# Will this change to a Trainium2 kernel pass its check?

The kernel runs 3 model parts in a row (swinl, fnetl, tinyllama) on the 8 cores of one Trainium2 chip. It is written with Tile and Bass and kept as a source tree under src/, which a build step joins into one file. The check builds it, runs it in the instruction-level simulator with the race detector on, and compares the outputs with a reference. The source before the change passes.

## The change

~~~diff
--- a/src/common/exchange.py
+++ b/src/common/exchange.py
@@ -29,4 +29,6 @@
         self._send(name, out, mine, None, rearrange="R (S p) n -> S (R p) n")
     def slices(self, name, mine):
         self._send(name, self.kn[name][:], mine, None, rearrange="R p S f -> S p R f")
+    def columns(self, name, mine):
+        self._send(name, self.kn[name][:], mine, None, repeat="R p j f -> S p j R f")
 
--- a/src/common/newton.py
+++ b/src/common/newton.py
@@ -11,4 +11,11 @@
         nc.vector.scalar_tensor_tensor(t, y, x, y, ALU.mult, ALU.mult)
         nc.vector.tensor_scalar(t, t, -0.5, 1.5, ALU.mult, ALU.add)
         nc.vector.tensor_tensor(y, y, t, ALU.mult)
+def wide(nc, y, x, t):
+    guess(nc, y, x)
+    for _ in range(3):
+        nc.vector.tensor_tensor(t, y, y, ALU.mult)
+        nc.vector.tensor_tensor(t, t, x, ALU.mult)
+        nc.vector.tensor_scalar(t, t, -0.5, 1.5, ALU.mult, ALU.add)
+        nc.vector.tensor_tensor(y, y, t, ALU.mult)
 
--- a/src/common/stream.py
+++ b/src/common/stream.py
@@ -6,13 +6,14 @@
         self.sems = [kn.tc.alloc_semaphore(f"stream{i}") for i in range(RING)]
         self.scratch = kn.nc.dram_tensor("stream_gate", [16, 2], mybir.dt.bfloat16)
         self.gates = 0
-    def issue(self, loads):
+    def issue(self, loads, queue=None):
+        queue = queue or self.kn.nc.sync
         for tile, parts, *more in loads:
             sem = self.sems[self.count % RING]
             self.count += 1
             with self.kn.tc.tile_critical(done={(sem, 16 * len(parts)): [tile[:], *more]}):
                 for out, src in parts:
-                    self.kn.nc.sync.dma_start(out=out, in_=src).then_inc(sem, 16)
+                    queue.dma_start(out=out, in_=src).then_inc(sem, 16)
     def gate(self, tile):
         self.kn.nc.sync.dma_start(out=self.scratch[self.gates : self.gates + 1, :], in_=tile[0:1, 0:2])
         self.gates += 1
--- a/src/common/vectors.py
+++ b/src/common/vectors.py
@@ -29,6 +29,6 @@
     evac.copy(nc, "v", cols[:, :n], ps[:])
     return views(kn, cols, names)
 def runs(kn, loaded, cols, names):
-    kn.nc.gpsimd.tensor_copy(cols[:], loaded[:])
+    kn.nc.vector.tensor_copy(cols[:], loaded[:])
     return views(kn, cols, names)
 
--- a/src/fnetl/norms.py
+++ b/src/fnetl/norms.py
@@ -1,6 +1,7 @@
+from src.common import newton
 from src.common.kinds import ACT, ALU, F32, P
 from src.common.norm import rsqrt
-from src.fnetl.config import CH, KT, LAST
+from src.fnetl.config import CH, EPS, KT, LAST
 WIDTH = {"last": CH, "rest": LAST}
 def center(kn, part, bank, square):
     nc, w, v = kn.nc, WIDTH[part], kn["v_" + part]
@@ -21,4 +22,20 @@
     r = kn.new("r_" + part)
     rsqrt(nc, r[:], ps[:], kn["eps6"][:])
     nc.vector.tensor_tensor(kn.new("n_" + part)[:], kn["c_" + part][:], r[:].unsqueeze(1).broadcast_to([P, KT, w]), ALU.mult)
+def scale_rest(kn, banks):
+    nc, part, r, diag = kn.nc, "rest", kn.new("r_rest"), kn.new("r_diag")
+    chunks = LAST // CH
+    ps = kn.psum("var_ps", [CH, chunks], F32, banks[0])
+    for c in range(chunks):
+        for k in range(KT):
+            nc.tensor.matmul(ps[:, c : c + 1], kn["sq_rest"][:, k, c * CH : (c + 1) * CH], kn["mean_w"][:, 0:1], start=k == 0, stop=k == KT - 1)
+    x, y, t = (r[:, i * chunks : (i + 1) * chunks] for i in range(3))
+    nc.vector.tensor_scalar(x, ps[:], EPS, None, ALU.add)
+    newton.wide(nc, y, x, t)
+    for c in range(chunks):
+        nc.vector.tensor_scalar(diag[:, c, :], kn["ident"][:CH, :CH], y[:, c : c + 1], None, ALU.mult)
+    wide = kn.psum("scale_ps", [P, LAST], F32, banks[1])
+    for c in range(chunks):
+        nc.tensor.matmul(wide[:, c * CH : (c + 1) * CH], kn["ones_f32"][:], diag[:, c, :], start=True, stop=True)
+    nc.vector.tensor_tensor(kn.new("n_" + part)[:], kn["c_" + part][:], wide[:].unsqueeze(1).broadcast_to([P, KT, LAST]), ALU.mult)
 
--- a/src/fnetl/out.py
+++ b/src/fnetl/out.py
@@ -3,10 +3,9 @@
     for j in range(4):
         src = kn["quad_rest"][32 * j : 32 * j + SH].rearrange("p c f -> p (c f)")
         kn.ex.gather(f"quad_all{j}", src)
-def y1_rest(kn):
+def y1_rest(kn, queues):
     for j in range(4):
         for c in range(3):
             dst = kn.outs[1][c * CH : (c + 1) * CH, j * QUAD : (j + 1) * QUAD].rearrange("(r p) f -> p r f", p=SH)
-            queue = kn.nc.sync if (j + c) % 2 == 0 else kn.nc.scalar
-            queue.dma_start(out=dst, in_=kn[f"quad_all{j}"][:, :, c * QUAD : (c + 1) * QUAD])
+            queues[(j + c) % len(queues)].dma_start(out=dst, in_=kn[f"quad_all{j}"][:, :, c * QUAD : (c + 1) * QUAD])
 
--- a/src/fnetl/plan.py
+++ b/src/fnetl/plan.py
@@ -14,9 +14,9 @@
     "f_bcol": ([P, KT], BF16, "f_dft", "f_dft"),
     "f_bias": ([P, FT], F32, "f_dft", "t_down"),
     "diag": ([P, KT, P], BF16, "f_dft", "t_down"),
-    "mean_w": ([P, P], BF16, "s_mlp", "t_mid"),
-    "sel": ([98, 32], BF16, "s_mlp", "end"),
-    "quad_mean": ([P, P], F32, "s_mlp", "end"),
+    "mean_w": ([P, P], BF16, "start", "t_up"),
+    "sel": ([98, 32], BF16, "start", "end"),
+    "quad_mean": ([P, P], F32, "start", "end"),
     "quad_g": ([P, 2, QUAD], BF16, "start", "end"),
     "g_last": ([P, 2, CH], BF16, "f_dft", "f_dft"),
     "xT_last": ([P, CH], BF16, "f_dft", "f_dft"),
@@ -33,9 +33,11 @@
     "sq_last": ([P, KT, CH], BF16, "f_norm", "f_norm"),
     "sq_rest": ([P, KT, LAST], BF16, "f_sum", "t_up"),
     "r_last": ([P, CH], F32, "f_norm", "f_norm"),
-    "r_rest": ([P, LAST], F32, "f_sum", "t_up"),
+    "r_rest": ([CH, 9], F32, "t_up", "t_up"),
+    "r_diag": ([CH, 3, CH], F32, "t_up", "t_up"),
+    "ones_f32": ([CH, P], F32, "start", "t_up"),
     "n_last": ([P, KT, CH], BF16, "f_norm", "f_mlp"),
-    "n_rest": ([P, KT, LAST], BF16, "f_sum", "t_down"),
+    "n_rest": ([P, KT, LAST], BF16, "t_up", "t_down"),
     "hid_last": ([P, FT, CH], BF16, "f_mlp", "f_mlp"),
     "hid_rest": ([P, FT, LAST], BF16, "t_mid", "t_down"),
     "quad_rest": ([P, 3, QUAD], BF16, "t_rest", "end"),
@@ -48,6 +50,6 @@
     PLAN[f"q_mv{_i}"] = ([P, 8], F32, "f_sum" if _last else "t_rest", "f_sum" if _last else "t_rest")
     PLAN[f"q_n{_i}"] = ([P, QUAD], F32, "f_sum" if _last else "t_rest", "f_sum" if _last else "t_rest")
     PLAN[f"quad_all{_i}"] = ([SH, CORES, 3 * QUAD], BF16, "t_rest", "end")
-PLAN["sel_wide"] = ([CH, CORES, SH], F32, "s_mlp", "s_mlp")
-PLAN["quad_wide"] = ([P, 7, P], F32, "s_mlp", "s_mlp")
+PLAN["sel_wide"] = ([CH, CORES, SH], F32, "start", "s_attn")
+PLAN["quad_wide"] = ([P, 7, P], F32, "start", "s_attn")
 
--- a/src/fnetl/prep.py
+++ b/src/fnetl/prep.py
@@ -4,6 +4,7 @@
 def constants(kn):
     nc = kn.nc
     nc.vector.memset(kn.new("mean_w")[:], 1.0 / D)
+    nc.vector.memset(kn.new("ones_f32")[:], 1.0)
     sel, wide = kn.new("sel"), kn.new("sel_wide")
     nc.vector.memset(sel[:], 0.0)
     nc.gpsimd.memset(wide[:], 1.0)
--- a/src/schedule.py
+++ b/src/schedule.py
@@ -15,9 +15,10 @@
 from src.tinyllama import plan as t_plan
 PHASES = (
     ["spread0", "spread1", "spread2", "late_all"],
-    ["early_all", "late_got0", "late_got1", "late_got2", "g_all_last", "v_last", "g_all_rest", *(f"early_got{r}" for r in range(4)), "got3", "zT", "v_rest"],
-    ["x_rows", "hid_all0", "hid_all1", "early_got4", "got0", "got1", "got2", "y2"],
-    ["y0_rows", *(f"quad_all{j}" for j in range(4))],
+    ["early_all", "late_got0", "late_got1", "late_got2", "g_all_last", "v_last", "g_all_rest"]
+    + ["early_got0", "early_got1", "got3", "v_rest", "early_got2", "zT", "early_got3", "early_got4"],
+    ["hid_all0", "hid_all1", "y0_rows", "x_rows", "got0", "got1", "y2", "got2"],
+    [f"quad_all{j}" for j in range(4)],
 )
 PLAN = {**consts.PLAN, **warm.PLAN, **s_plan.PLAN, **f_plan.PLAN, **t_plan.PLAN}
 def run(tc, ins, outs):
@@ -35,45 +36,49 @@
     warm.make(kn)
     warm.spin(kn, 10, 7)
     ex.open(PHASES[0])
-    s_load.late_small(kn)
     stream.issue(s_load.weights(kn, ("w_k", "w_q")))
     swinl.begin(kn)
-    warm.spin(kn, 8, 7)
-    stream.issue(s_load.bias(kn, 0))
+    warm.spin(kn, 6, 7)
     stream.issue(s_load.weights(kn, ("w_v",)))
     stream.issue(s_load.bias(kn, 1))
     stream.issue(s_load.bias(kn, 2))
     stream.issue(s_load.spread_tokens(kn))
     stream.issue(s_load.weights(kn, ("w_o", "w_up", "w_down")))
+    s_load.late_small(kn)
     spread.perm(kn)
     spread.slides(kn)
     spread.sel16(kn)
     f_load.small(kn)
     t_load.small(kn)
+    prep.constants(kn)
     stream.issue(f_load.weights(kn))
-    stream.issue(t_load.gate_up(kn))
-    stream.issue(t_load.down(kn))
+    gate_up_loads = t_load.gate_up(kn)
+    stream.issue(gate_up_loads[:4])
     swinl.attention(kn)
+    stream.gate(kn["late_all"][:, 0, :])
+    stream.issue(gate_up_loads[4:6])
+    ex.open(PHASES[1])
     proj.early(kn)
     tables.use(kn, tables.GELU)
-    ex.open(PHASES[1])
+    proj.send_early(kn)
     f_load.bias_rows(kn, (3,))
-    proj.send_early(kn)
-    prep.constants(kn)
-    warm.spin(kn, 16, 5)
+    prep.columns(kn)
+    t_load.columns(kn)
+    warm.spin(kn, 10, 5)
+    prep.fold(kn, 6)
+    dft.negate_sin(kn)
     swinl.late(kn)
-    swinl.early_up(kn, (0, 3))
-    swinl.late_sum(kn)
-    dft.negate_sin(kn)
+    fold.unit(kn, 0, 0, "gsgs")
+    swinl.late_sum(kn, [lambda: swinl.early_up(kn, (0, 3), (0,)), lambda: swinl.early_up(kn, (0, 3), (1,))])
     dft.tokens(kn, "last", (1, 2, 3))
+    fold.unit(kn, 1, 0, "gsgs")
+    swinl.early_up(kn, (0, 3), (2,))
     swinl.early_up(kn, (3, 5))
     tables.use(kn, tables.LN_EXP)
-    prep.columns(kn)
-    t_load.columns(kn)
-    fold.unit(kn, 0, 0, "gsgs")
     dft.features(kn, "last", 4)
-    prep.fold(kn, 5)
-    fold.unit(kn, 1, 0, "gsgs")
+    stream.gate(kn["v_last"][:, 0, :])
+    stream.issue(gate_up_loads[6:])
+    stream.issue(t_load.down(kn))
     dft.tokens(kn, "rest", (1, 2, 3), behind="v_last")
     norms.center(kn, "last", 0, "s")
     swinl.early_down(kn, 0, (6, 7))
@@ -86,48 +91,51 @@
     tables.use(kn, tables.LN_EXP)
     fold.unit(kn, 0, 1, "gsgs")
     dft.features(kn, "rest", 1)
-    swinl.early_down(kn, 2, (2, 3))
     ps = sums.total(kn, 3, 0)
     sums.norm(kn, 3, ps, 7, kn.new("z_own")[:], tables=True)
+    swinl.early_down(kn, 2, (2, 3))
     handover.send(kn, 7)
+    tables.use(kn, tables.SILU)
     fold.unit(kn, 1, 1, "gsgs")
     swinl.early_down(kn, 3, (5, 6))
+    swinl.early_down(kn, 4, (3, 4))
+    ex.open(PHASES[2])
     gate_up.begin(kn)
     gate_up.in_order(kn)
     norms.center(kn, "rest", 7, "v")
     ps0 = gate_up.matmuls(kn, 0)
     gate_up.mean_square(kn)
-    ex.open(PHASES[2])
-    norms.scale(kn, "rest", 5)
-    tables.use(kn, tables.SILU)
     gate_up.hidden(kn, 0, ps0)
-    s_sums.send_rows_late(kn)
     ps1 = gate_up.matmuls(kn, 1)
     gate_up.turn_and_send(kn, 0)
     gate_up.hidden(kn, 1, ps1)
     gate_up.turn_and_send(kn, 1)
     tables.use(kn, tables.GELU)
+    norms.scale_rest(kn, (0, 1))
+    s_sums.early(kn, (2, 3), "vs")
+    s_sums.send_rows_early(kn)
+    s_sums.send_rows_late(kn)
     f_load.bias_rows(kn, (0, 1, 2))
-    swinl.early_down(kn, 4, (0, 1))
-    f_mlp.up(kn, "rest", (2, 3))
-    for ch in range(3):
-        f_mlp.down(kn, "rest", ch, kn.new(f"part{ch}"), ((0, 1), (2, 3), (4, 5))[ch], "vs")
-        sums.send(kn, ch)
+    f_mlp.up(kn, "rest", (4, 5))
+    f_mlp.down(kn, "rest", 0, kn.new("part0"), (0, 1), "vs")
+    sums.send(kn, 0)
     y2 = down.begin(kn)
     down.half(kn, y2, 0)
+    f_mlp.down(kn, "rest", 1, kn.new("part1"), (2, 3), "vs")
+    sums.send(kn, 1)
     down.half(kn, y2, 1)
     down.finish(kn, y2)
+    f_mlp.down(kn, "rest", 2, kn.new("part2"), (4, 5), "vs")
+    sums.send(kn, 2)
+    s_sums.rows_early(kn, kn.nc.sync)
+    s_sums.rows_late(kn, kn.nc.scalar)
+    handover.y1_rows(kn, 0, "s")
     ex.open(PHASES[3])
     kn.new("quad_rest")
     for ch in range(3):
         ps = sums.total(kn, ch, 1 + ch)
         sums.norm(kn, ch, ps, 4, kn["quad_rest"][:, ch, :])
     out.send_rest(kn)
-    s_sums.early(kn, (5, 6), "vs")
-    s_sums.send_rows_early(kn)
-    handover.y1_rows(kn, 0, "s")
-    s_sums.rows_late(kn)
-    out.y1_rest(kn)
-    s_sums.rows_early(kn)
+    out.y1_rest(kn, (kn.nc.sync, kn.nc.scalar))
     ex.close()
 
--- a/src/swinl/layer.py
+++ b/src/swinl/layer.py
@@ -1,12 +1,13 @@
 from src.common import vectors, warm
 from src.common.kinds import F32, P
-from src.swinl import mlp, norms, order, proj, qkv, sums
+from src.swinl import load, mlp, norms, order, proj, qkv, sums
 from src.swinl.attention import Attention
 from src.swinl.config import BLOCKS, BLOCKS2, FT, LATE, RUNS, RUNS2
 def begin(kn):
     cols = vectors.runs(kn, kn["s_run"], kn.new("s_runs"), RUNS)
     norms.first_stats(kn)
     norms.first_turn(kn, cols)
+    kn.stream.issue(load.bias(kn, 0), kn.nc.scalar)
     kn.s_cols = vectors.blocks(kn, kn["s_rows"], kn.new("s_cols"), BLOCKS, 7)
     qkv.begin(kn)
 def attention(kn):
@@ -27,13 +28,15 @@
         out = kn.new(f"late_part{r}")
         mlp.down(kn, "late", r, out, ((5, 0), (1, 2), (3, 4))[r], "vs")
         mlp.send_late(kn, r, out)
-def late_sum(kn):
+def late_sum(kn, between):
     ps = kn.psum("x_ps", [P, LATE, P], F32, 5)
     kn.new("x")
     for r in range(LATE):
         sums.late(kn, r, ps, "v")
-def early_up(kn, tiles):
-    for m in range(FT):
+        if r < len(between):
+            between[r]()
+def early_up(kn, tiles, ms=range(FT)):
+    for m in ms:
         mlp.up(kn, "early", tiles, m, (6, 7, 0)[m])
 def early_down(kn, r, banks):
     out = kn.new(f"early_part{r}")
--- a/src/swinl/load.py
+++ b/src/swinl/load.py
@@ -16,13 +16,13 @@
     return [(x, [(x[r * SH : (r + 1) * SH, :], kn.ins["swinl_x"][bass.ds(kn.pid * SH + r * P, SH), :]) for r in range(CORES)])]
 def small(kn):
     q = kn.nc.scalar
-    vectors.load_runs(kn, q, kn.new("s_run"), RUNS)
     first = BIAS_ZERO - (P - 1) - kn.half * OWN
     table = kn.new("table")
     for a in range(3):
         for i in range(2):
             src = bass.AP(kn.ins["swinl_pos_bias"], first + (8 * a + 4 * i) * BIAS_ROW, [[BIAS_ROW, 4], [1, BIAS_SPAN]])
             q.dma_start(out=table[4 * a : 4 * a + 4, i, :], in_=src)
+    vectors.load_runs(kn, q, kn.new("s_run"), RUNS)
     vectors.load_blocks(kn, q, kn.new("s_rows"), BLOCKS)
 def late_small(kn):
     q = kn.nc.gpsimd
--- a/src/swinl/plan.py
+++ b/src/swinl/plan.py
@@ -13,20 +13,20 @@
     "pb1": ([P, UNITS // 3, WINDOW, 2], BF16, "start", "s_attn"),
     "pb2": ([P, UNITS // 3, WINDOW, 2], BF16, "start", "s_attn"),
     "w_up": ([P, KT, FF], BF16, "start", "f_mlp"),
-    "w_down": ([P, FT, D], BF16, "start", "t_mid"),
+    "w_down": ([P, FT, D], BF16, "start", "t_up"),
     "perm": ([P, P], BF16, "start", "s_proj"),
-    "perm_early": ([P, 96], BF16, "start", "t_rest"),
-    "slide": ([P, SLIDE], BF16, "start", "s_norm"),
+    "perm_early": ([P, 96], BF16, "start", "t_up"),
+    "slide": ([P, SLIDE], BF16, "start", "s_attn"),
     "own_slide": ([P, P], BF16, "start", "t_up"),
     "table": ([UNITS, 2, BIAS_SPAN], BF16, "start", "s_attn"),
     "pairs": ([UNITS, BIAS_SPAN, 2], BF16, "start", "s_attn"),
     "b_down": ([P, D], BF16, "start", "s_proj"),
-    "sel16": ([P, 2, 32], BF16, "start", "t_rest"),
-    "sel16_wide": ([P, CORES, SH], F32, "start", "s_norm"),
+    "sel16": ([P, 2, 32], BF16, "start", "t_up"),
+    "sel16_wide": ([P, CORES, SH], F32, "start", "s_attn"),
     "s_rows": ([12, P], BF16, "start", "s_attn"),
     "s_rows2": ([6, P], BF16, "start", "s_attn"),
     "s_run": ([P, 12], BF16, "start", "s_norm"),
-    "s_run2": ([P, 15], BF16, "start", "s_norm"),
+    "s_run2": ([P, 15], BF16, "start", "s_attn"),
     "s_cols": ([P, 12], F32, "start", "s_attn"),
     "s_cols2": ([P, 6], F32, "start", "s_attn"),
     "s_runs": ([P, 12], F32, "start", "s_norm"),
@@ -39,20 +39,20 @@
     "kT": ([P, KT, WINDOW], BF16, "s_attn", "s_attn"),
     "v": ([P, 2, HEADS, DIM + 1], BF16, "s_attn", "s_attn"),
     "mixT": ([P, KT, P], BF16, "s_attn", "s_proj"),
-    "x1b": ([P, D], BF16, "s_proj", "t_rest"),
+    "x1b": ([P, D], BF16, "s_proj", "t_up"),
     "h2": ([P, D], BF16, "s_proj", "s_proj"),
     "h2_late": ([P, KT, LATE * SH], BF16, "s_proj", "s_mlp"),
     "h2_early": ([P, KT, EARLY * SH], BF16, "s_proj", "f_dft"),
     "late_all": ([P, CORES, KT * LATE * SH], BF16, "start", "s_mlp"),
     "early_all": ([P, CORES, KT * EARLY * SH], BF16, "s_proj", "f_mlp"),
     "hid_late": ([P, FT, LATE * P], BF16, "s_mlp", "s_mlp"),
-    "hid_early": ([P, FT, EARLY * P], BF16, "s_mlp", "t_mid"),
+    "hid_early": ([P, FT, EARLY * P], BF16, "s_mlp", "t_up"),
     "x": ([P, LATE, P], BF16, "s_mlp", "end"),
     "bn": ([P, 3, 2, 6], F32, "s_norm", "s_proj"),
     "mv": ([P, 3, 4], F32, "s_norm", "s_proj"),
-    "x_rows": ([P, CORES, LATE * P], BF16, "t_up", "end"),
-    "y0_rows": ([EARLY * SH, CORES, D], BF16, "t_rest", "end"),
-    "y0_early": ([EARLY * SH, D], BF16, "t_rest", "end"),
+    "x_rows": ([P, LATE, CORES, P], BF16, "t_up", "end"),
+    "y0_rows": ([EARLY * SH, CORES, D], BF16, "t_up", "end"),
+    "y0_early": ([EARLY * SH, D], BF16, "t_up", "end"),
 }
 for _i in range(E_RING):
     PLAN[f"e{_i}"] = ([P, 2, WINDOW], BF16, "s_attn", "s_attn")
@@ -66,6 +66,6 @@
     PLAN[f"late_part{_i}"] = ([P, WIDE], BF16, "s_mlp", "f_dft")
     PLAN[f"late_got{_i}"] = ([P, CORES, P], BF16, "s_proj", "s_mlp")
 for _i in range(EARLY):
-    PLAN[f"early_part{_i}"] = ([P, D], BF16, "f_norm", "t_mid")
-    PLAN[f"early_got{_i}"] = ([P, D], BF16, "s_proj" if _i < 4 else "t_up", "t_rest")
+    PLAN[f"early_part{_i}"] = ([P, D], BF16, "s_mlp", "t_up")
+    PLAN[f"early_got{_i}"] = ([P, D], BF16, "s_proj", "t_up")
 
--- a/src/swinl/sums.py
+++ b/src/swinl/sums.py
@@ -17,15 +17,14 @@
         evac.copy(nc, engines[n], out[:, a:b], ps[: EARLY * SH, :])
 def send_rows_early(kn):
     kn.ex.gather("y0_rows", kn["y0_early"][:])
-def rows_early(kn):
+def rows_early(kn, queue):
     dst = kn.outs[0][: EARLY * P, :].rearrange("(r s i) f -> r i s f", r=EARLY, i=SH)
     for r in range(EARLY):
-        kn.nc.sync.dma_start(out=dst[r], in_=kn["y0_rows"][SH * r : SH * (r + 1)])
+        queue.dma_start(out=dst[r], in_=kn["y0_rows"][SH * r : SH * (r + 1)])
 def send_rows_late(kn):
-    kn.ex.gather("x_rows", kn["x"][:].rearrange("p r f -> p (r f)"))
-def rows_late(kn):
+    kn.ex.columns("x_rows", kn["x"][:])
+def rows_late(kn, queue):
     for r in range(LATE):
         first = (EARLY + r) * P
-        dst = kn.outs[0][first : first + P, :].rearrange("p (c f) -> p c f", f=P)
-        kn.nc.sync.dma_start(out=dst, in_=kn["x_rows"][:, : D // P, r * P : (r + 1) * P])
+        queue.dma_start(out=kn.outs[0][first : first + P, :], in_=kn["x_rows"][:, r, : D // P, :].rearrange("p c f -> p (c f)"))
 
~~~

## Review

Nothing has been printed yet besides the change itself, which moves constants, stream loads, exchanges and the f_rest norm scale. Which files make up the source tree, so that each side of the change can be opened?

~~~text
$ wc -l src/*
    1 src/NAME
  206 src/build.py
   43 src/common/arena.py
   18 src/common/consts.py
   17 src/common/context.py
   16 src/common/evac.py
   31 src/common/exchange.py
    9 src/common/kinds.py
   13 src/common/newton.py
   11 src/common/norm.py
    4 src/common/order.py
    6 src/common/stages.py
   18 src/common/stream.py
    5 src/common/tables.py
    3 src/common/turn.py
   33 src/common/vectors.py
    8 src/common/warm.py
   13 src/fnetl/config.py
   31 src/fnetl/dft.py
   27 src/fnetl/load.py
   20 src/fnetl/mlp.py
   23 src/fnetl/norms.py
   11 src/fnetl/out.py
   52 src/fnetl/plan.py
   35 src/fnetl/prep.py
   28 src/fnetl/sums.py
   18 src/main.py
  132 src/schedule.py
   56 src/swinl/attention.py
   25 src/swinl/config.py
   41 src/swinl/layer.py
   48 src/swinl/load.py
   27 src/swinl/mlp.py
   28 src/swinl/norms.py
   33 src/swinl/order.py
   70 src/swinl/plan.py
   50 src/swinl/proj.py
   24 src/swinl/qkv.py
   24 src/swinl/spread.py
   30 src/swinl/sums.py
   11 src/tinyllama/config.py
   24 src/tinyllama/down.py
   19 src/tinyllama/fold.py
   41 src/tinyllama/gate_up.py
   20 src/tinyllama/handover.py
   27 src/tinyllama/load.py
   25 src/tinyllama/plan.py
 1455 total
~~~

The order in src/schedule.py moves many tiles across the build without yet showing where they lie. How does src/common/arena.py turn the stage names of the plans into offsets, and does it stop two live tiles from sharing bytes?

~~~text
$ cat -n src/common/arena.py | sed -n '1,43p'
1	import concourse.bass as bass
2	from concourse import mybir
3	from src.common.stages import index
4	SBUF_BYTES = 208 * 1024 - 512
5	BANK_BYTES = 2048
6	ALIGN = 64
7	def nbytes(shape, dtype):
8	    n = mybir.dt.size(dtype)
9	    for d in shape[1:]:
10	        n *= d
11	    return -(-n // ALIGN) * ALIGN
12	def place(plan):
13	    todo = sorted(plan, key=lambda n: (index(plan[n][2]), -nbytes(*plan[n][:2])))
14	    done, where, top = [], {}, 0
15	    for name in todo:
16	        shape, dtype, first, last = plan[name]
17	        size, a, b = nbytes(shape, dtype), index(first), index(last)
18	        taken = sorted((o, o + s) for o, s, x, y in done if x <= b and a <= y)
19	        at = 0
20	        for lo, hi in taken:
21	            if at + size <= lo:
22	                break
23	            at = max(at, hi)
24	        done.append((at, size, a, b))
25	        where[name] = at
26	        top = max(top, at + size)
27	    assert top <= SBUF_BYTES, f"the plan needs {top} bytes per partition, {SBUF_BYTES} are there"
28	    return where, top
29	class Arena:
30	    def __init__(self, tc, stack, plan):
31	        self.plan = plan
32	        self.where, self.top = place(plan)
33	        self.sbuf = stack.enter_context(tc.tile_pool(name="arena", bufs=1))
34	        self.banks = stack.enter_context(tc.tile_pool(name="banks", bufs=1, space=bass.MemoryType.PSUM))
35	        self.count = 0
36	    def __getitem__(self, name):
37	        shape, dtype, _, _ = self.plan[name]
38	        self.count += 1
39	        return self.sbuf.tile(shape, dtype, name=f"{name}_{self.count}", offset=self.where[name])
40	    def psum(self, name, shape, dtype, bank):
41	        assert 0 <= bank < 8
42	        self.count += 1
43	        return self.banks.tile(shape, dtype, name=f"{name}_{self.count}", offset=bank * BANK_BYTES)
~~~

The interval test in src/common/arena.py line 18 uses stage indices, which are not printed yet. What is the whole stage order in src/common/stages.py?

~~~text
$ cat -n src/common/stages.py | sed -n '1,6p'
1	STAGES = (
2	    "start", "s_norm", "s_attn", "s_proj", "s_mlp",
3	    "f_dft", "f_norm", "f_mlp", "f_sum", "t_up", "t_mid", "t_down", "t_rest", "end",
4	)
5	def index(stage):
6	    return STAGES.index(stage)
~~~

The interval of each tile comes from the plans. Which tiles and stage intervals does src/swinl/plan.py hold, so that overlaps after the change can be worked through?

~~~text
$ cat -n src/swinl/plan.py | sed -n '1,70p'
1	from src.common.kinds import BF16, CORES, F32, P
2	from src.swinl.config import BIAS_SPAN, D, DIM, EARLY, FF, FT, HEADS, KT, LATE, OWN, SH, SLIDE, UNITS, WIDE, WINDOW
3	E_RING, T_RING = 4, 3
4	PLAN = {
5	    "x_win0": ([P, D], BF16, "start", "s_norm"),
6	    "x_win1": ([P, D], BF16, "start", "s_norm"),
7	    "x_mine": ([P, D], BF16, "start", "s_proj"),
8	    "w_q": ([P, KT, D], BF16, "start", "s_attn"),
9	    "w_k": ([P, KT, D], BF16, "start", "s_attn"),
10	    "w_v": ([P, KT, D], BF16, "start", "s_attn"),
11	    "w_o": ([P, KT, D], BF16, "start", "s_proj"),
12	    "pb0": ([P, UNITS // 3, WINDOW, 2], BF16, "start", "s_attn"),
13	    "pb1": ([P, UNITS // 3, WINDOW, 2], BF16, "start", "s_attn"),
14	    "pb2": ([P, UNITS // 3, WINDOW, 2], BF16, "start", "s_attn"),
15	    "w_up": ([P, KT, FF], BF16, "start", "f_mlp"),
16	    "w_down": ([P, FT, D], BF16, "start", "t_mid"),
17	    "perm": ([P, P], BF16, "start", "s_proj"),
18	    "perm_early": ([P, 96], BF16, "start", "t_rest"),
19	    "slide": ([P, SLIDE], BF16, "start", "s_norm"),
20	    "own_slide": ([P, P], BF16, "start", "t_up"),
21	    "table": ([UNITS, 2, BIAS_SPAN], BF16, "start", "s_attn"),
22	    "pairs": ([UNITS, BIAS_SPAN, 2], BF16, "start", "s_attn"),
23	    "b_down": ([P, D], BF16, "start", "s_proj"),
24	    "sel16": ([P, 2, 32], BF16, "start", "t_rest"),
25	    "sel16_wide": ([P, CORES, SH], F32, "start", "s_norm"),
26	    "s_rows": ([12, P], BF16, "start", "s_attn"),
27	    "s_rows2": ([6, P], BF16, "start", "s_attn"),
28	    "s_run": ([P, 12], BF16, "start", "s_norm"),
29	    "s_run2": ([P, 15], BF16, "start", "s_norm"),
30	    "s_cols": ([P, 12], F32, "start", "s_attn"),
31	    "s_cols2": ([P, 6], F32, "start", "s_attn"),
32	    "s_runs": ([P, 12], F32, "start", "s_norm"),
33	    "s_runs2": ([P, 15], F32, "start", "f_mlp"),
34	    "s_flat": ([1, D], BF16, "start", "s_proj"),
35	    "h0": ([P, D], BF16, "s_norm", "s_norm"),
36	    "h1": ([P, D], BF16, "s_norm", "s_norm"),
37	    "hT": ([P, KT, WINDOW], BF16, "s_norm", "s_attn"),
38	    "qT": ([P, KT, OWN], BF16, "s_attn", "s_attn"),
39	    "kT": ([P, KT, WINDOW], BF16, "s_attn", "s_attn"),
40	    "v": ([P, 2, HEADS, DIM + 1], BF16, "s_attn", "s_attn"),
41	    "mixT": ([P, KT, P], BF16, "s_attn", "s_proj"),
42	    "x1b": ([P, D], BF16, "s_proj", "t_rest"),
43	    "h2": ([P, D], BF16, "s_proj", "s_proj"),
44	    "h2_late": ([P, KT, LATE * SH], BF16, "s_proj", "s_mlp"),
45	    "h2_early": ([P, KT, EARLY * SH], BF16, "s_proj", "f_dft"),
46	    "late_all": ([P, CORES, KT * LATE * SH], BF16, "start", "s_mlp"),
47	    "early_all": ([P, CORES, KT * EARLY * SH], BF16, "s_proj", "f_mlp"),
48	    "hid_late": ([P, FT, LATE * P], BF16, "s_mlp", "s_mlp"),
49	    "hid_early": ([P, FT, EARLY * P], BF16, "s_mlp", "t_mid"),
50	    "x": ([P, LATE, P], BF16, "s_mlp", "end"),
51	    "bn": ([P, 3, 2, 6], F32, "s_norm", "s_proj"),
52	    "mv": ([P, 3, 4], F32, "s_norm", "s_proj"),
53	    "x_rows": ([P, CORES, LATE * P], BF16, "t_up", "end"),
54	    "y0_rows": ([EARLY * SH, CORES, D], BF16, "t_rest", "end"),
55	    "y0_early": ([EARLY * SH, D], BF16, "t_rest", "end"),
56	}
57	for _i in range(E_RING):
58	    PLAN[f"e{_i}"] = ([P, 2, WINDOW], BF16, "s_attn", "s_attn")
59	    PLAN[f"top{_i}"] = ([P, 2], F32, "s_attn", "s_attn")
60	for _i in range(T_RING):
61	    PLAN[f"eT{_i}"] = ([P, 2, 2, P], BF16, "s_attn", "s_attn")
62	    PLAN[f"inv{_i}"] = ([P, 8], F32, "s_attn", "s_attn")
63	    PLAN[f"mix{_i}"] = ([P, 256], BF16, "s_attn", "s_proj")
64	    PLAN[f"spread{_i}"] = ([P, 256], BF16, "start", "s_proj")
65	for _i in range(LATE):
66	    PLAN[f"late_part{_i}"] = ([P, WIDE], BF16, "s_mlp", "f_dft")
67	    PLAN[f"late_got{_i}"] = ([P, CORES, P], BF16, "s_proj", "s_mlp")
68	for _i in range(EARLY):
69	    PLAN[f"early_part{_i}"] = ([P, D], BF16, "f_norm", "t_mid")
70	    PLAN[f"early_got{_i}"] = ([P, D], BF16, "s_proj" if _i < 4 else "t_up", "t_rest")
~~~

The changed rows of src/fnetl/plan.py are seen in the change itself, while not all of its untouched rows are printed yet. Which tiles, widths and stages stand in the rest of that plan?

~~~text
$ cat -n src/fnetl/plan.py | sed -n '1,52p'
1	from src.common.kinds import BF16, CORES, F32, P
2	from src.fnetl.config import CH, D, FF, FT, KT, LAST, QUAD, SH, TOK, TT
3	PLAN = {
4	    "cd0": ([P, KT, P], BF16, "start", "f_sum"),
5	    "cd1": ([P, KT, P], BF16, "start", "f_sum"),
6	    "ct0": ([P, TT, TOK], BF16, "start", "f_norm"),
7	    "ct1": ([P, TT, TOK], BF16, "start", "f_norm"),
8	    "f_up": ([P, KT, FF], BF16, "start", "t_down"),
9	    "f_down": ([P, FT, D], BF16, "start", "t_down"),
10	    "f_run": ([P, FT], BF16, "start", "f_dft"),
11	    "f_runs": ([P, FT], F32, "f_dft", "f_norm"),
12	    "f_rows": ([16, P], BF16, "start", "f_dft"),
13	    "f_cols": ([P, 16], F32, "f_dft", "f_norm"),
14	    "f_bcol": ([P, KT], BF16, "f_dft", "f_dft"),
15	    "f_bias": ([P, FT], F32, "f_dft", "t_down"),
16	    "diag": ([P, KT, P], BF16, "f_dft", "t_down"),
17	    "mean_w": ([P, P], BF16, "s_mlp", "t_mid"),
18	    "sel": ([98, 32], BF16, "s_mlp", "end"),
19	    "quad_mean": ([P, P], F32, "s_mlp", "end"),
20	    "quad_g": ([P, 2, QUAD], BF16, "start", "end"),
21	    "g_last": ([P, 2, CH], BF16, "f_dft", "f_dft"),
22	    "xT_last": ([P, CH], BF16, "f_dft", "f_dft"),
23	    "g_all_last": ([P, CORES, 2 * CH], BF16, "s_proj", "f_dft"),
24	    "vT_last": ([P, CH], BF16, "f_dft", "f_norm"),
25	    "g_rest": ([P, 2, LAST], BF16, "f_norm", "f_mlp"),
26	    "xT_rest": ([P, LAST], BF16, "f_norm", "f_sum"),
27	    "g_all_rest": ([P, CORES, 2 * LAST], BF16, "s_proj", "f_sum"),
28	    "vT_rest": ([P, LAST], BF16, "f_sum", "t_up"),
29	    "v_last": ([P, KT, CH], BF16, "s_proj", "f_norm"),
30	    "v_rest": ([P, KT, LAST], BF16, "s_proj", "t_up"),
31	    "c_last": ([P, KT, CH], BF16, "f_norm", "f_norm"),
32	    "c_rest": ([P, KT, LAST], BF16, "f_sum", "t_up"),
33	    "sq_last": ([P, KT, CH], BF16, "f_norm", "f_norm"),
34	    "sq_rest": ([P, KT, LAST], BF16, "f_sum", "t_up"),
35	    "r_last": ([P, CH], F32, "f_norm", "f_norm"),
36	    "r_rest": ([P, LAST], F32, "f_sum", "t_up"),
37	    "n_last": ([P, KT, CH], BF16, "f_norm", "f_mlp"),
38	    "n_rest": ([P, KT, LAST], BF16, "f_sum", "t_down"),
39	    "hid_last": ([P, FT, CH], BF16, "f_mlp", "f_mlp"),
40	    "hid_rest": ([P, FT, LAST], BF16, "t_mid", "t_down"),
41	    "quad_rest": ([P, 3, QUAD], BF16, "t_rest", "end"),
42	}
43	for _i in range(4):
44	    _last = _i == 3
45	    PLAN[f"part{_i}"] = ([CH, D], BF16, "f_mlp" if _last else "t_down", "f_sum" if _last else "t_rest")
46	    PLAN[f"got{_i}"] = ([98, D], BF16, "s_proj" if _last else "t_up", "f_sum" if _last else "t_rest")
47	    PLAN[f"q_bn{_i}"] = ([P, 6], F32, "f_sum" if _last else "t_rest", "f_sum" if _last else "t_rest")
48	    PLAN[f"q_mv{_i}"] = ([P, 8], F32, "f_sum" if _last else "t_rest", "f_sum" if _last else "t_rest")
49	    PLAN[f"q_n{_i}"] = ([P, QUAD], F32, "f_sum" if _last else "t_rest", "f_sum" if _last else "t_rest")
50	    PLAN[f"quad_all{_i}"] = ([SH, CORES, 3 * QUAD], BF16, "t_rest", "end")
51	PLAN["sel_wide"] = ([CH, CORES, SH], F32, "s_mlp", "s_mlp")
52	PLAN["quad_wide"] = ([P, 7, P], F32, "s_mlp", "s_mlp")
~~~

Hazard open: stream semaphores shared by two queues. In which docs pages are semaphore races between queues and the done counts of a critical section described?

~~~text
$ grep -rnE 'semaphore race|same semaphore|tile_critical|two queues|different queues|in order on (a|one|the same) queue|shared_outs|stream=' docs
(library or docs, not printed)
~~~

The grep hit docs/trainium-docs/programming-models/02-tile.md, among other places at lines 118 to 140, on critical sections. What do its lines 80 to 155 say about a section with done counts, whose DMAs reuse a semaphore?

~~~text
$ cat -n docs/trainium-docs/programming-models/02-tile.md | sed -n '78,157p'
(library or docs, not printed)
~~~

For a semaphore listed in a section's done=, page 02-tile.md line 157 has this core's increment wait for the previous section's full count, so the pb0 queue likely does not race. New hazard: prep.columns and prep.fold run before swinl.late, while their tiles start at f_dft and may lie on tiles ending s_mlp. Which tiles do they create in src/fnetl/prep.py, and which engines and inputs do they use?

~~~text
$ cat -n src/fnetl/prep.py | sed -n '1,35p'
1	from src.common import vectors
2	from src.common.kinds import ALU, CORES, F32, P, X
3	from src.fnetl.config import BLOCKS, CH, D, FT, KT, RUNS, SH
4	def constants(kn):
5	    nc = kn.nc
6	    nc.vector.memset(kn.new("mean_w")[:], 1.0 / D)
7	    sel, wide = kn.new("sel"), kn.new("sel_wide")
8	    nc.vector.memset(sel[:], 0.0)
9	    nc.gpsimd.memset(wide[:], 1.0)
10	    nc.gpsimd.affine_select(wide[:], wide[:], [[-SH, CORES], [-1, SH]], ALU.is_equal, 0.0, base=0, channel_multiplier=1)
11	    with nc.allow_low_precision("0 or 1"):
12	        nc.vector.tensor_reduce(sel[:CH, :SH], wide[:].rearrange("p r t -> p t r"), X, ALU.add)
13	    nc.vector.memset(sel[96:98, :SH], 1.0)
14	    quad, q4 = kn.new("quad_mean"), kn.new("quad_wide")
15	    nc.gpsimd.memset(q4[:], 0.25)
16	    for d in range(7):
17	        nc.gpsimd.affine_select(q4[:, d, :], q4[:, d, :], [[-1, P]], ALU.is_equal, 0.0, base=32 * (d - 3), channel_multiplier=1)
18	    nc.vector.tensor_reduce(quad[:], q4[:].rearrange("p d j -> p j d"), X, ALU.add)
19	def columns(kn):
20	    nc = kn.nc
21	    kn.f_cols = vectors.blocks(kn, kn["f_rows"], kn.new("f_cols"), BLOCKS, 7)
22	    kn.f_runs = vectors.runs(kn, kn["f_run"], kn.new("f_runs"), RUNS)
23	    nc.vector.tensor_copy(kn.new("f_bcol")[:], kn.f_cols["fnetl_b_a0"])
24	    diag = kn.new("diag")
25	    for k in range(KT):
26	        nc.vector.tensor_scalar(diag[:, k, :], kn["ident"][:], kn.f_cols["fnetl_g_a0"][:, k : k + 1], 1.0 / CORES, ALU.mult, ALU.mult)
27	def fold(kn, bank):
28	    nc, up = kn.nc, kn["f_up"]
29	    ps = kn.psum("fold_ps", [P, FT], F32, bank)
30	    for m in range(FT):
31	        for k in range(KT):
32	            nc.tensor.matmul(ps[:, m : m + 1], up[:, k, m::FT], kn["f_bcol"][:, k : k + 1], start=k == 0, stop=k == KT - 1)
33	    nc.vector.tensor_tensor(kn.new("f_bias")[:], ps[:], kn.f_runs["fnetl_b_m0up"], ALU.add)
34	    for k in range(KT):
35	        nc.vector.tensor_scalar(up[:, k, :], up[:, k, :], kn.f_cols["fnetl_g_a0"][:, k : k + 1], None, ALU.mult)
~~~

diag, f_bias, f_bcol, f_runs and f_cols are now made ahead of swinl.late, while the rows of late_all, hid_late and late_got run to s_mlp. Which sizes fix their offsets?

~~~text
$ grep -rnE '^((CHUNK|HALF|OUT|TOK|ZK|TT|QUAD|CH|LAST|FF|FT|KT|SH|D|EPS|P|CORES|BLOCKS|RUNS)\b.* = |(BF16|F32).* = |P, )' src
src/swinl/config.py:1:D = 768
src/swinl/config.py:2:KT = 6
src/swinl/config.py:8:FF = 384
src/swinl/config.py:9:FT = 3
src/swinl/config.py:10:EPS = 1e-5
src/swinl/config.py:16:SH = 16
src/swinl/config.py:20:BLOCKS = ["swinl_" + n for n in ("b_q", "b_k")]
src/swinl/config.py:22:RUNS = ["swinl_" + n for n in ("g_a", "b_a")]
src/common/kinds.py:2:BF16 = mybir.dt.bfloat16
src/common/kinds.py:3:F32 = mybir.dt.float32
src/common/kinds.py:7:P = 128
src/common/kinds.py:8:CORES = 8
src/tinyllama/config.py:1:D = 2048
src/tinyllama/config.py:2:KT = 16
src/tinyllama/config.py:3:CHUNK = 4
src/tinyllama/config.py:4:ZK = 8
src/tinyllama/config.py:5:TOK = 96
src/tinyllama/config.py:6:SH = 12
src/tinyllama/config.py:7:EPS = 1e-6
src/tinyllama/config.py:8:FF = 704
src/tinyllama/config.py:9:HALF = 352
src/tinyllama/config.py:11:OUT = 256
src/fnetl/config.py:1:D = 1024
src/fnetl/config.py:2:KT = 8
src/fnetl/config.py:3:TOK = 384
src/fnetl/config.py:4:TT = 3
src/fnetl/config.py:5:FT = 4
src/fnetl/config.py:6:FF = 512
src/fnetl/config.py:7:EPS = 1e-6
src/fnetl/config.py:8:CH = 96
src/fnetl/config.py:9:SH = 12
src/fnetl/config.py:10:LAST = 288
src/fnetl/config.py:11:QUAD = 256
src/fnetl/config.py:12:BLOCKS = ["fnetl_" + n for n in ("g_a0", "b_a0")]
src/fnetl/config.py:13:RUNS = ["fnetl_b_m0up"]
~~~

First-fit over the plans puts diag at 49152 to 51200 on late_got0, and f_bias, f_cols, f_bcol and f_runs between 56768 and 57088, within hid_late at 56000 to 58304. What does Tile do when an older tile is used after a newer one claimed its bytes?

~~~text
$ grep -rnE 'offset=|after (it|its|the) .*(released|slot|reused)|released tile|use.after.(release|free)|overlap.*tile.*(deadlock|wait|release)|(deadlock|cycle).*(tile|slot|pool|release)' docs/trainium-docs/programming-models/02-tile.md
(library or docs, not printed)
~~~

Line 48 of 02-tile.md says of tiles placed with offset= that Tile holds back the first write of one until every tile that was written before it on those bytes has had its last use. Do lines 46 to 70 add an exception, or say what happens when that last use is scheduled behind the write?

~~~text
$ cat -n docs/trainium-docs/programming-models/02-tile.md | sed -n '46,70p'
(library or docs, not printed)
~~~

On which engine and in which order are f_bias, f_cols, f_runs, diag and late_got last used, so that a wait of hid_late or diag on that use can be closed or shown to block?

~~~text
$ grep -rnE '"f_bias"|f_cols|f_runs|"diag"|t_g\b|late_got|"hid_late"|"hid_" \+|def (up|late|tokens|features|negate_sin|center)\(|got\[|GELU|SILU|Gelu' src
src/swinl/sums.py:4:def late(kn, r, ps, eng):
src/swinl/sums.py:5:    nc, got = kn.nc, kn[f"late_got{r}"]
src/swinl/sums.py:7:        nc.tensor.matmul(ps[:, r, :], kn["ident"][:], got[:, c, :], start=c == 0, stop=c == CORES - 1)
src/swinl/layer.py:22:def late(kn):
src/swinl/layer.py:23:    kn.new("hid_late"), kn.new("hid_early")
src/swinl/mlp.py:5:def up(kn, part, tiles, m, bank):
src/swinl/mlp.py:11:    nc.scalar.activation(kn["hid_" + part][:, m, a * P : b * P], ps[:], ACT.Gelu_apprx_tanh, bias=kn.s_runs2["swinl_b_up"][:, m : m + 1])
src/swinl/mlp.py:18:            nc.tensor.matmul(ps[:], kn["hid_" + part][:, k, r * P : (r + 1) * P], kn["w_down"][:, k, a:b], start=k == 0, stop=not late and k == FT - 1)
src/swinl/mlp.py:25:    kn.ex.slices(f"late_got{r}", part[:].rearrange("p (s f) -> p s f", f=P))
src/swinl/plan.py:48:    "hid_late": ([P, FT, LATE * P], BF16, "s_mlp", "s_mlp"),
src/swinl/plan.py:67:    PLAN[f"late_got{_i}"] = ([P, CORES, P], BF16, "s_proj", "s_mlp")
src/swinl/load.py:9:def tokens(kn):
src/schedule.py:18:    ["early_all", "late_got0", "late_got1", "late_got2", "g_all_last", "v_last", "g_all_rest", *(f"early_got{r}" for r in range(4)), "got3", "zT", "v_rest"],
src/schedule.py:58:    tables.use(kn, tables.GELU)
src/schedule.py:81:    tables.use(kn, tables.GELU)
src/schedule.py:102:    tables.use(kn, tables.SILU)
src/schedule.py:109:    tables.use(kn, tables.GELU)
src/common/tables.py:2:GELU = "gelu_apprx_tanh_and_others"
src/common/tables.py:3:SILU = "silu_and_others"
src/tinyllama/fold.py:7:        at, g = second[:, k, :], kn.t_g[:, ZK + c * CHUNK + k : ZK + c * CHUNK + k + 1]
src/tinyllama/fold.py:15:        at, g = first[:, k, :], kn.t_g[:, c * CHUNK + k : c * CHUNK + k + 1]
src/tinyllama/load.py:10:    kn.t_g = vectors.blocks(kn, kn["t_rows"], kn.new("t_cols"), ["tinyllama_g_m"], 7)["tinyllama_g_m"]
src/fnetl/mlp.py:5:def up(kn, part, banks):
src/fnetl/mlp.py:6:    nc, w, hid = kn.nc, WIDTH[part], kn.new("hid_" + part)
src/fnetl/mlp.py:11:        nc.scalar.activation(hid[:, m, :], ps[:], ACT.Gelu_apprx_tanh, bias=kn["f_bias"][:, m : m + 1])
src/fnetl/mlp.py:17:            nc.tensor.matmul(ps[:], kn["hid_" + part][:, k, at], kn["f_down"][:, k, n * 512 : (n + 1) * 512], start=k == 0, stop=False)
src/fnetl/mlp.py:19:            nc.tensor.matmul(ps[:, k * P : (k + 1) * P], kn["n_" + part][:, 4 * n + k, at], kn["diag"][:, 4 * n + k, :], start=False, stop=k == 3)
src/fnetl/plan.py:11:    "f_runs": ([P, FT], F32, "f_dft", "f_norm"),
src/fnetl/plan.py:13:    "f_cols": ([P, 16], F32, "f_dft", "f_norm"),
src/fnetl/plan.py:15:    "f_bias": ([P, FT], F32, "f_dft", "t_down"),
src/fnetl/plan.py:16:    "diag": ([P, KT, P], BF16, "f_dft", "t_down"),
src/fnetl/dft.py:5:def negate_sin(kn):
src/fnetl/dft.py:8:def tokens(kn, part, banks, behind=None):
src/fnetl/dft.py:22:def features(kn, part, bank, behind=None):
src/fnetl/load.py:26:        q.dma_start(out=got[96:97, :], in_=kn.ins["fnetl_b_m0down"][:].unsqueeze(0))
src/fnetl/load.py:27:        q.dma_start(out=got[97:98, :], in_=kn.ins["fnetl_b_a0"][:].unsqueeze(0))
src/fnetl/norms.py:5:def center(kn, part, bank, square):
src/fnetl/prep.py:21:    kn.f_cols = vectors.blocks(kn, kn["f_rows"], kn.new("f_cols"), BLOCKS, 7)
src/fnetl/prep.py:22:    kn.f_runs = vectors.runs(kn, kn["f_run"], kn.new("f_runs"), RUNS)
src/fnetl/prep.py:23:    nc.vector.tensor_copy(kn.new("f_bcol")[:], kn.f_cols["fnetl_b_a0"])
(44 lines in all)
~~~

Line 48 of 02-tile.md stands for these tiles placed with offset=; line 62 adds that the compile ends with a deadlock if a single instruction takes its input from a tile and puts its output into a second tile that shares those bytes. The last search put f_bias and hid_late both on nc.scalar, at src/fnetl/mlp.py line 11 and src/swinl/mlp.py line 11. Does the check stop on that order?

## Verdict

1. The change moves prep.columns and prep.fold ahead of swinl.late. The plan rows of diag, f_bias, f_cols and f_runs still start at f_dft. late_got0 and hid_late still end at s_mlp.
2. Before, late and late_sum ran first, so src/common/arena.py line 18 could share bytes between these groups.
3. First-fit over the new plans: late_got0 at 49152 to 51200 (8*128*2 bytes); diag, also 8*128*2, fits that gap. hid_late is 56000 to 58304 (3*384*2). g_last 384, xT_last 192 and vT_last 192 fill 56000 to 56768; the 64-byte tiles, f_bias among them, follow, up to 57088.
4. Page 02-tile.md line 48: a first write waits for the last use of tiles written earlier there. prep.fold writes f_bias; then nc.scalar writes hid_late (src/swinl/mlp.py line 11), which waits for f_mlp.up "rest" reading f_bias on nc.scalar (src/fnetl/mlp.py line 11), traced later. Under manual_schedule, nc.scalar likely keeps traced order: a cycle. diag and late_got0 clash likewise.
5. Closed: stream semaphores (listed in done=; line 157 of that page).
6. Open: PSUM banks of scale_rest, peak SBUF after f_dft, values of newton.wide. These weigh less than step 4, which comes out as a deadlock.

Forecast: deadlock.

## The check

~~~text
tile_stack_swinl_fnetl_tinyllama.py: 45 modules, 1334 lines
E   concourse.bass_interp.DeadlockException: Deadlock detected!
E   Tile diag_201_943 (needed by I-944, InstTensorScalarPtr from src/fnetl/prep.py:27) is waiting for a slot of tag 'offset=49152 bytes=2048 bufs=1 align_bytes=32' of pool 'arena' (bufs=1); all of that tag's slots are held by late_got0_182_898.
E   If the tiles on a line above must be live at the same time, raise bufs= for their tag or give some of them another tag.
E   If tiles on the same bytes must be live at the same time, give one of them other bytes, for example with offset= or a larger ring window.
Core 0 deadlocked waiting for tile slot diag_201_943 (space=SB, bytes=262144, tag=Some("offset=49152 bytes=2048 bufs=1 align_bytes=32_arena_95")) in I-944
(cores stuck: [0]; every core's waits and its program are in check.log)
1 failed
~~~

## Finding the cause

The check stopped as forecast: diag waits for late_got0 on bytes 49152 to 51200. With rows moved to s_mlp, dft.negate_sin still runs before swinl.late. Which tiles does src/fnetl/dft.py create there, and do they also start too late?

~~~text
$ cat -n src/fnetl/dft.py | sed -n '1,31p'
1	from src.common import evac
2	from src.common.kinds import ALU, CORES, F32, P
3	from src.fnetl.config import LAST, TOK, TT
4	SPAN = {"last": (LAST, TOK), "rest": (0, LAST)}
5	def negate_sin(kn):
6	    st = kn["ct1"]
7	    kn.nc.vector.tensor_scalar(st[:], st[:], -1.0, None, ALU.mult)
8	def tokens(kn, part, banks, behind=None):
9	    nc, x, (lo, hi) = kn.nc, kn["x"], SPAN[part]
10	    w, g, xT = hi - lo, kn.new("g_" + part), kn.new("xT_" + part)
11	    ps = kn.psum("xT_ps", [P, w], F32, banks[2])
12	    for j in range(lo // P, -(-hi // P)):
13	        a, b = max(lo, j * P), min(hi, (j + 1) * P)
14	        nc.tensor.matmul(ps[:, a - lo : b - lo], x[:, j, :], kn["ident"][:, a - j * P : b - j * P], start=True, stop=True)
15	    for s in range(2):
16	        gp = kn.psum("g_ps", [P, w], F32, banks[s])
17	        for j in range(TT):
18	            nc.tensor.matmul(gp[:], x[:, j, :], kn[f"ct{s}"][:, j, lo:hi], start=j == 0, stop=j == TT - 1)
19	        evac.copy(nc, "vs"[s], g[:, s, :], gp[:])
20	    kn.ex.gather("g_all_" + part, g[:].rearrange("p s t -> p (s t)"), behind)
21	    evac.copy(nc, "s", xT[:], ps[:])
22	def features(kn, part, bank, behind=None):
23	    nc, (lo, hi), every = kn.nc, SPAN[part], kn["g_all_" + part]
24	    w = hi - lo
25	    ps = kn.psum("y_ps", [P, w], F32, bank)
26	    for r in range(CORES):
27	        for s in range(2):
28	            nc.tensor.matmul(ps[:], kn[f"cd{s}"][:, r, :], every[:, r, s * w : (s + 1) * w], start=r + s == 0, stop=r + s == CORES)
29	    v = kn.new("vT_" + part)
30	    nc.vector.tensor_tensor(v[:], ps[:], kn["xT_" + part][:], ALU.add)
31	    kn.ex.gather("v_" + part, v[:], behind)
~~~

The new schedule puts one f_mlp.down call, with banks (2, 3), between down.begin and down.finish. Which PSUM banks does src/tinyllama/down.py hold across its halves?

~~~text
$ cat -n src/tinyllama/down.py | sed -n '1,24p'
1	import concourse.bass as bass
2	from src.common import evac
3	from src.common.kinds import CORES, F32, P
4	from src.tinyllama.config import OUT, PARTS, TOK
5	BANK = 7
6	def begin(kn):
7	    return kn.psum("y2_ps", [TOK, OUT], F32, BANK)
8	def residual(kn, ps):
9	    for i in range(2):
10	        z = kn["z"][:, bass.ds((kn.pid % 4) * 2 + i, 1), :].rearrange("p k t -> p (k t)")
11	        kn.nc.tensor.matmul(ps[:, i * P : (i + 1) * P], z, kn["ident"][:], start=False, stop=False)
12	def half(kn, ps, n):
13	    every = kn[f"hid_all{n}"]
14	    for r in range(CORES):
15	        for c, kk in enumerate(PARTS):
16	            last = n == 1 and r == CORES - 1 and c == len(PARTS) - 1
17	            kn.nc.tensor.matmul(ps[:], every[:kk, r, c * TOK : (c + 1) * TOK], kn[f"wd{n}"][:kk, r, c, :], start=n + r + c == 0, stop=last)
18	    if n == 0:
19	        residual(kn, ps)
20	def finish(kn, ps):
21	    nc, out = kn.nc, kn.new("t_out")
22	    evac.copy(nc, "v", out[:], ps[:])
23	    kn.ex.gather("y2", out[:])
24	    nc.sync.dma_start(out=kn.outs[2][:, :], in_=kn["y2"][:].rearrange("t r f -> t (r f)"))
~~~

norms.center and scale_rest now lie around gate_up calls. Which banks and tiles does src/tinyllama/gate_up.py hold?

~~~text
$ cat -n src/tinyllama/gate_up.py | sed -n '1,41p'
1	from src.common import evac, newton
2	from src.common.kinds import ACT, ALU, BF16, F32, P
3	from src.tinyllama.config import CHUNK, EPS, HALF, PARTS, SH, TOK, ZK
4	from src.tinyllama.handover import views
5	BANKS, MS_BANK, TURN_BANKS = ((0, 1), (2, 3)), 4, (5, 6)
6	def in_order(kn):
7	    nc, z, zT = kn.nc, kn.new("z"), views(kn)
8	    out = z[:].rearrange("p k (r t) -> p k r t", t=SH)
9	    nc.vector.tensor_copy(out[:, : ZK // 2], zT[:, : ZK // 2])
10	    nc.scalar.copy(out[:, ZK // 2 :], zT[:, ZK // 2 :])
11	    nc.scalar.activation(kn.new("z_sq")[:], z[:], ACT.Square)
12	def mean_square(kn):
13	    nc, ps = kn.nc, kn.psum("ms_ps", [TOK, 1], F32, MS_BANK)
14	    for k in range(ZK):
15	        nc.tensor.matmul(ps[:], kn["z_sq"][:, k, :], kn["t_mean"][:], start=k == 0, stop=k == ZK - 1)
16	    r = kn.new("t_rms")
17	    nc.vector.tensor_scalar(r[:, 1:2], ps[:], EPS, None, ALU.add)
18	    newton.column(nc, r[:, 0:1], r[:, 1:2], r[:, 2:3])
19	def matmuls(kn, n):
20	    nc = kn.nc
21	    out = []
22	    for i in range(2):
23	        ps = kn.psum("gu_ps", [TOK, HALF], F32, BANKS[n][i])
24	        for k in range(ZK):
25	            nc.tensor.matmul(ps[:], kn["z"][:, k, :], kn[f"wg{i}{k // CHUNK}"][:, k % CHUNK, n * HALF : (n + 1) * HALF], start=k == 0, stop=k == ZK - 1)
26	        out.append(ps)
27	    return out
28	def hidden(kn, n, ps):
29	    nc, silu, hid = kn.nc, kn["t_silu"], kn["t_hid"]
30	    nc.scalar.activation(silu[:, n, :], ps[0][:], ACT.Silu, scale=kn["t_rms"][:, 0:1])
31	    nc.vector.scalar_tensor_tensor(hid[:, n, :], ps[1][:], kn["t_rms"][:, 0:1], silu[:, n, :], ALU.mult, ALU.mult)
32	def turn_and_send(kn, n):
33	    nc, ps = kn.nc, kn.psum("hidT_ps", [P, 3, TOK], BF16, TURN_BANKS[n])
34	    out = kn[f"t_hidT{n}"]
35	    for c, kk in enumerate(PARTS):
36	        nc.tensor.transpose(ps[:kk, c, :], kn["t_hid"][:, n, c::3], kn["ident"][:TOK, :TOK])
37	    evac.copy(nc, "v", out[: PARTS[0], 0, :], ps[: PARTS[0], 0, :])
38	    evac.copy(nc, "v", out[: PARTS[1], 1:, :], ps[: PARTS[1], 1:, :])
39	    kn.ex.gather(f"hid_all{n}", out[:].rearrange("p c t -> p (c t)"))
40	def begin(kn):
41	    kn.new("t_silu"), kn.new("t_hid")
~~~

After the change, which rows in src hold stage f_dft as the first stage, so that the list of tiles made ahead of swinl.late is complete?

~~~text
$ grep -rnE '"f_dft", "' src
src/common/stages.py:3:    "f_dft", "f_norm", "f_mlp", "f_sum", "t_up", "t_mid", "t_down", "t_rest", "end",
src/tinyllama/plan.py:5:    "t_cols": ([P, KT], F32, "f_dft", "t_up"),
src/fnetl/plan.py:11:    "f_runs": ([P, FT], F32, "f_dft", "f_norm"),
src/fnetl/plan.py:13:    "f_cols": ([P, 16], F32, "f_dft", "f_norm"),
src/fnetl/plan.py:14:    "f_bcol": ([P, KT], BF16, "f_dft", "f_dft"),
src/fnetl/plan.py:15:    "f_bias": ([P, FT], F32, "f_dft", "t_down"),
src/fnetl/plan.py:16:    "diag": ([P, KT, P], BF16, "f_dft", "t_down"),
src/fnetl/plan.py:21:    "g_last": ([P, 2, CH], BF16, "f_dft", "f_dft"),
src/fnetl/plan.py:22:    "xT_last": ([P, CH], BF16, "f_dft", "f_dft"),
src/fnetl/plan.py:24:    "vT_last": ([P, CH], BF16, "f_dft", "f_norm"),
~~~

The list of rows with f_dft first is complete: g_last, xT_last and vT_last are made in dft.tokens and dft.features behind swinl.late_sum, negate_sin makes no tile, and down holds bank 7 alone of its own. The six tiles of prep.columns, prep.fold and t_load.columns remain. Does the kernel build with these six rows starting at s_mlp?

The message names diag (src/fnetl/prep.py line 27) waiting for bytes 49152 to 51200, held by late_got0. The change moved prep.columns, t_load.columns and prep.fold in src/schedule.py ahead of swinl.late and swinl.late_sum, but left f_dft as first stage of f_runs, f_cols, f_bcol, f_bias and diag in src/fnetl/plan.py and of t_cols in src/tinyllama/plan.py. src/common/arena.py line 18 therefore treats late_got0 and hid_late, which end at s_mlp, as gone. Phase 1 takes late_got0; then nc.vector should write diag, which waits for the last use of late_got0 in sums.late. That use needs swinl.late and its sends, traced behind the write. f_bias and t_cols likely clash with hid_late too: their last uses are traced behind its first write.

~~~diff
--- a/src/fnetl/plan.py
+++ b/src/fnetl/plan.py
@@ -8,12 +8,12 @@
     "f_up": ([P, KT, FF], BF16, "start", "t_down"),
     "f_down": ([P, FT, D], BF16, "start", "t_down"),
     "f_run": ([P, FT], BF16, "start", "f_dft"),
-    "f_runs": ([P, FT], F32, "f_dft", "f_norm"),
+    "f_runs": ([P, FT], F32, "s_mlp", "f_norm"),
     "f_rows": ([16, P], BF16, "start", "f_dft"),
-    "f_cols": ([P, 16], F32, "f_dft", "f_norm"),
-    "f_bcol": ([P, KT], BF16, "f_dft", "f_dft"),
-    "f_bias": ([P, FT], F32, "f_dft", "t_down"),
-    "diag": ([P, KT, P], BF16, "f_dft", "t_down"),
+    "f_cols": ([P, 16], F32, "s_mlp", "f_norm"),
+    "f_bcol": ([P, KT], BF16, "s_mlp", "f_dft"),
+    "f_bias": ([P, FT], F32, "s_mlp", "t_down"),
+    "diag": ([P, KT, P], BF16, "s_mlp", "t_down"),
     "mean_w": ([P, P], BF16, "start", "t_up"),
     "sel": ([98, 32], BF16, "start", "end"),
     "quad_mean": ([P, P], F32, "start", "end"),
--- a/src/tinyllama/plan.py
+++ b/src/tinyllama/plan.py
@@ -2,7 +2,7 @@
 from src.tinyllama.config import CHUNK, HALF, KT, OUT, SH, TOK, ZK
 PLAN = {
     "t_rows": ([KT, P], BF16, "start", "f_dft"),
-    "t_cols": ([P, KT], F32, "f_dft", "t_up"),
+    "t_cols": ([P, KT], F32, "s_mlp", "t_up"),
     "t_mean": ([P, 1], BF16, "start", "t_up"),
     "zT_own": ([P, ZK, SH], BF16, "f_sum", "f_sum"),
     "z_own": ([P, 256], BF16, "f_sum", "f_sum"),
~~~

The six tiles should no longer share bytes with late_got0 or hid_late, the plan likely still fits in SBUF, and the scheduler's cycle should go away. The check likely passes, with values of the new norm scale and the phase order as the remaining doubt.

~~~text
tile_stack_swinl_fnetl_tinyllama.py: 45 modules, 1334 lines
Relative error of output 0 in the simulator: 4.618e-03
Relative error of output 1 in the simulator: 6.329e-03
Relative error of output 2 in the simulator: 7.771e-03
1 passed
~~~

The fix was run again with one part left out at a time (lines of the changed kernel):
- src/fnetl/plan.py:11: needed; without it: E   concourse.bass_interp.DeadlockException: Deadlock detected!
- src/fnetl/plan.py:13: needed; without it: E   concourse.bass_interp.DeadlockException: Deadlock detected!
- src/tinyllama/plan.py:5: needed; without it: E   concourse.bass_interp.DeadlockException: Deadlock detected!

## Why

The change moved prep.columns, t_load.columns and prep.fold in src/schedule.py ahead of swinl.late, but their six tiles kept f_dft as first stage. src/common/arena.py line 18 lets tiles with disjoint stage intervals share bytes, so diag lay on late_got0, whose row ends at s_mlp. Tile's scheduler reported a deadlock at the build: diag waited for bytes held by late_got0, whose reads in swinl.late_sum come later. With all six rows starting at s_mlp, the check passed. Leaving out the part at src/fnetl/plan.py line 11 or 13, or src/tinyllama/plan.py line 5, deadlocked again.

In these runs the check deadlocked while tiles made ahead of swinl.late had rows starting at f_dft; it passed with the six made behind swinl.late_sum, as before the change, or with their rows starting at s_mlp.

Read before the verdict: src/common/arena.py:1-43, src/common/stages.py:1-6, src/swinl/plan.py:1-70, src/fnetl/plan.py:1-52, docs/trainium-docs/programming-models/02-tile.md:78-157, src/fnetl/prep.py:1-35, docs/trainium-docs/programming-models/02-tile.md:46-70.
